# Will this change to a Trainium2 kernel pass its check?

The kernel runs 3 model parts in a row (fnetl, yuan, dsdec) on the 8 cores of one Trainium2 chip. It is written with Tile and Bass and kept as a source tree under src/, which a build step joins into one file. The check builds it, runs it in the instruction-level simulator with the race detector on, and compares the outputs with a reference. The source before the change passes.

## The change

~~~diff
--- a/src/common/arena.py
+++ b/src/common/arena.py
@@ -1,3 +1,4 @@
+import math
 from dataclasses import dataclass
 from concourse import mybir
 SBUF_BYTES = 212_800
@@ -18,9 +19,9 @@
         for d in self.shape[1:]:
             n *= d
         return -(-n // ALIGN) * ALIGN
-def place(bufs):
+def fit(bufs):
     placed = []
-    for b in sorted((b for b in bufs if not b.on), key=lambda b: (b.born, -(b.dies - b.born), -b.bytes)):
+    for b in bufs:
         rivals = sorted((o for o in placed if o.born <= b.dies and b.born <= o.dies), key=lambda o: o.offset)
         at = 0
         for o in rivals:
@@ -28,9 +29,22 @@
                 break
             at = max(at, o.offset + o.bytes)
         b.offset = at
-        assert at + b.bytes <= SBUF_BYTES, f"{b.name}: {b.bytes} bytes do not fit at step {b.born} (at {at})"
         placed.append(b)
-    return {b.name: b for b in bufs}
+    return max(b.offset + b.bytes for b in placed)
+def place(bufs):
+    own = [b for b in bufs if not b.on]
+    size = [math.sqrt(b.bytes) * (b.dies - b.born + 2) for b in own]
+    best, seed = SBUF_BYTES + 1, 1
+    for attempt in range(400):
+        keys = []
+        for s in size:
+            seed = seed * 1103515245 + 12345 & 0x7FFFFFFF
+            keys.append(s * (1 + attempt / 200 * (seed / 0x7FFFFFFF - 0.5)))
+        used = fit([b for _, b in sorted(zip(keys, own), key=lambda x: (-x[0], x[1].name))])
+        if used <= SBUF_BYTES:
+            return {b.name: b for b in bufs}
+        best = min(best, used)
+    raise AssertionError(f"the buffers do not fit: {best} bytes at best")
 class Arena:
     def __init__(self, pool, bufs):
         self.pool, self.plan, self.live = pool, place(bufs), {}
--- a/src/common/kit.py
+++ b/src/common/kit.py
@@ -8,6 +8,10 @@
         self.ex = None
         self.stream = Stream(self, loads)
         self.evacs = 0
+    def warm(self, us, bank=7):
+        ps = self.ps.take(bank)
+        for _ in range(int(us / 0.22)):
+            self.nc.tensor.matmul(ps[:, :], self.ident[:], self.sb["zeros"][:], start=True, stop=True)
     def evac(self, out, in_, scale=None):
         self.evacs += 1
         if self.evacs % 2:
--- a/src/common/setup.py
+++ b/src/common/setup.py
@@ -9,6 +9,7 @@
     return [
         Buf("ident", (P, P), BF16, 0, end),
         Buf("select", (P, len(TILES), HALF), BF16, 0, STEP["over"]),
+        Buf("zeros", (P, 512), BF16, 0, end),
         Buf("minus_half", (P, 1), F32, 0, end),
         Buf("ones", (P, P), F32, 0, end),
         *(Buf(f"land.{name}", (P, n), BF16, 0, end, landing=True) for name, n in LANDINGS.items()),
@@ -17,13 +18,13 @@
         Buf("mean_of", (CORES, P), F32, 0, end),
     ]
 def clear(k):
+    k.ident = k.sb["ident"]
+    consts.identity(k.nc, k.ident[:])
     for name in ("thin0", "thin1"):
-        k.nc.gpsimd.memset(k.sb["land." + name][:], 0.0)
+        k.nc.vector.memset(k.sb["land." + name][:], 0.0)
 def run(k):
     nc = k.nc
-    ident = k.sb["ident"]
-    consts.identity(nc, ident[:])
-    k.ident = ident
+    nc.gpsimd.memset(k.sb["zeros"][:], 0.0)
     nc.vector.memset(k.sb["minus_half"][:], -0.5)
     nc.vector.memset(k.sb["ones"][:], 1.0)
     nc.vector.memset(k.sb["one_bf"][:], 1.0)
--- a/src/common/stream.py
+++ b/src/common/stream.py
@@ -1,16 +1,29 @@
 from dataclasses import dataclass
+RING = 24
+DMA = 16
 @dataclass
 class Load:
     buf: str
-    dst: object
-    src: object
+    parts: object
     step: int
 class Stream:
     def __init__(self, kit, loads):
-        self.kit, self.loads = kit, list(loads)
+        self.kit, self.loads, self.turn = kit, list(loads), 0
+        self.ring = [kit.tc.alloc_semaphore(f"stream{i}") for i in range(RING)]
     def pump(self, step):
-        nc = self.kit.nc
+        kit, batch = self.kit, []
         while self.loads and self.loads[0].step <= step:
-            load = self.loads.pop(0)
-            nc.sync.dma_start(out=load.dst(self.kit.sb[load.buf]), in_=load.src(self.kit.ins))
+            batch.append(self.loads.pop(0))
+        while batch:
+            now, batch = batch[:RING], batch[RING:]
+            done = {}
+            with kit.tc.tile_critical(name=f"stream_{self.turn}", done=done):
+                for load in now:
+                    sem = self.ring[self.turn % RING]
+                    self.turn += 1
+                    tile = kit.sb[load.buf]
+                    parts = load.parts(tile, kit.ins)
+                    for dst, src in parts:
+                        kit.nc.sync.dma_start(out=dst, in_=src).then_inc(sem, DMA)
+                    done[(sem, DMA * len(parts))] = [tile]
 
--- a/src/common/vectors.py
+++ b/src/common/vectors.py
@@ -45,9 +45,9 @@
         nc.scalar.dma_start(out=vrow[r.row : r.row + r.rows, r.at : r.at + r.cols], in_=src)
 def load_own(k):
     name, n = OWN
-    pid = k.nc.sync.partition_id()
+    pid = k.nc.scalar.partition_id()
     src = k.ins[name][:].rearrange("(k p) -> k p", p=P)
-    k.nc.sync.dma_start(out=k.sb["vecs"][TOTAL - n : TOTAL, :], in_=src[k.bass.ds(pid * n, n), :])
+    k.nc.scalar.dma_start(out=k.sb["vecs"][TOTAL - n : TOTAL, :], in_=src[k.bass.ds(pid * n, n), :])
 def columns(k):
     nc, cols = k.nc, k.sb["cols"]
     ps = k.ps.flip((0, 1))
@@ -80,12 +80,13 @@
     five = slice(0, 5)
     for h in range(2):
         cols = slice(512 * h, 512 * h + 512)
-        for i, pick in enumerate((0, 3, 4)):
-            spread(k, k.sb["f.bc"][:, i, cols], [(five, pick)], cols, 2 + (3 * h + i) % 4)
-        spread(k, k.sb["f.bias"][:, cols], [(five, 1), (five, 2)], cols, 6 + h)
+        affine = k.sb["f.affine2"]
+        for i, out in enumerate((k.sb["f.gain1"][:, cols], affine[:, 0, cols], affine[:, 1, cols])):
+            spread(k, out, [(five, (0, 3, 4)[i])], cols, 2 + (3 * h + i) % 4)
+        spread(k, k.sb["f.bias"][:, cols], [(five, 1), (five, 2)], cols, 4 + h)
     spread(k, k.sb["y.gm"][:], [(slice(32, 36), 0)], slice(0, 512), 2)
     spread(k, k.sb["d.ga"][:], [(slice(64, 68), 0)], slice(0, 512), 3)
     spread(k, k.sb["d.gm"][:], [(slice(64, 68), 0)], slice(512, 1024), 4)
     spread(k, k.sb["d.gc"][:], [(slice(96, 97), 0)], slice(0, 512), 5)
-    spread(k, k.sb["d.cs"][:].rearrange("b i f -> b (i f)"), [(slice(96, 97), 0)], slice(512, 576), 6)
+    spread(k, k.sb["d.cs"][:].rearrange("b i f -> b (i f)"), [(slice(96, 97), 0)], slice(512, 576), 2)
 
--- a/src/dsdec/plan.py
+++ b/src/dsdec/plan.py
@@ -2,9 +2,9 @@
 from src.common.steps import STEP
 from src.common.stream import Load
 from src.common.types import BF16, CORES, F32, P
+from src.yuan.plan import down_parts, tiles
 from src.dsdec.config import CC, HALF, HEADS, KV, LAT, PAD, ROT, ROW, S, SEQS, SI
 BLOCKS = 3
-TAIL = HALF - 2 * P
 ROWS = SEQS * PAD
 def bufs():
     def b(name, shape, dtype, born, dies, landing=False, on=""):
@@ -21,10 +21,10 @@
     return cache + [
         b("x", (P, 512), BF16, "query", "mix"),
         b("wq", (P, 16, HEADS * 192), BF16, "att", "query"),
-        b("wkv", (P, 16, KV), BF16, "att", "query"),
+        b("wkv", (P, 16, KV), BF16, "sum", "query"),
         b("uk", (P, CC, HEADS * P), BF16, "att", "sum"),
         b("ukT", (P, HEADS, LAT), BF16, "sum", "query"),
-        b("uv", (P, CC, HEADS * P), BF16, "att", "mix"),
+        b("uv", (P, CC, HEADS * P), BF16, "sum", "mix"),
         b("turner", (P, P), BF16, "norm1", "query"),
         b("wo", (P, HEADS, 2048), BF16, "query", "mix"),
         b("wgu", (P, 16, 2, 2 * HALF), BF16, "last", "end"),
@@ -68,36 +68,25 @@
     ]
 def loads():
     out = []
-    def load(buf, dst, src, step):
-        out.append(Load("d." + buf, dst, src, STEP[step]))
-    def tiles(name):
-        return lambda ins: ins["dsdec_" + name][:, :].rearrange("(k p) n -> p k n", p=P)
+    def load(buf, parts, step):
+        out.append(Load("d." + buf, parts, STEP[step]))
     def cache(b, step):
         for name in ("lat", "rot"):
-            load(
-                f"{name}{b}",
-                lambda t: t[:],
-                lambda ins, name=name: ins[f"dsdec_{name}_past"][b].rearrange("(p i) c -> p i c", p=P),
-                step,
-            )
-    load("uk", lambda t: t[:], lambda ins: ins["dsdec_w_uk"][:, :, :].rearrange("(k p) h e -> p k (h e)", p=P), "att")
-    load("wq", lambda t: t[:], tiles("w_q"), "att")
-    load("wkv", lambda t: t[:], tiles("w_kv"), "att")
+            past = f"dsdec_{name}_past"
+            load(f"{name}{b}", lambda t, ins, past=past: [(t[:], ins[past][b].rearrange("(p i) c -> p i c", p=P))], step)
+    def heads(name):
+        return lambda t, ins: [(t[:], ins["dsdec_" + name][:, :, :].rearrange("(k p) h e -> p k (h e)", p=P))]
+    def whole(name):
+        return lambda t, ins: [(t[:], tiles(ins["dsdec_" + name][:, :]))]
+    load("uk", heads("w_uk"), "att")
+    load("wq", whole("w_q"), "att")
     cache(0, "o")
     cache(1, "o")
-    load("uv", lambda t: t[:], lambda ins: ins["dsdec_w_uv"][:, :, :].rearrange("(k p) h e -> p k (h e)", p=P), "o")
+    load("wkv", whole("w_kv"), "sum")
+    load("uv", heads("w_uv"), "sum")
     cache(2, "query")
-    load("wo", lambda t: t[:], tiles("w_o"), "query")
-    for u in range(2):
-        at = u * HALF
-        load(
-            "wd",
-            lambda t, u=u: t[:, u, :2, :],
-            lambda ins, at=at: ins["dsdec_w_down"][at : at + 2 * P, :].rearrange("(b p) n -> p b n", p=P),
-            "gate",
-        )
-        load("wd", lambda t, u=u: t[:TAIL, u, 2, :], lambda ins, at=at: ins["dsdec_w_down"][at + 2 * P : at + HALF, :], "gate")
-    for i, name in enumerate(("w_gate", "w_up")):
-        load("wgu", lambda t, i=i: t[:, :, i, :], tiles(name), "last")
+    load("wo", whole("w_o"), "query")
+    load("wd", lambda t, ins: down_parts(t, ins["dsdec_w_down"], HALF), "gate")
+    load("wgu", lambda t, ins: [(t[:, :, i, :], tiles(ins["dsdec_" + n][:, :])) for i, n in enumerate(("w_gate", "w_up"))], "last")
     return out
 
--- a/src/fnetl/dft.py
+++ b/src/fnetl/dft.py
@@ -4,12 +4,12 @@
     k.nc.vector.memset(k.sb["f.rows"][32:64, :, :], 0.0)
     k.nc.vector.memset(k.sb["f.xres"][32:64, :], 0.0)
 def own_rows(k):
-    pid = k.nc.sync.partition_id()
+    pid = k.nc.scalar.partition_id()
     x = k.ins["fnetl_x"][:, :].rearrange("(r two) d -> two r d", two=2)
     xres = k.sb["f.xres"]
     from_row = k.bass.ds(pid * HALF, HALF)
-    k.nc.sync.dma_start(out=xres[0:HALF, :], in_=x[1, from_row, :])
-    k.nc.sync.dma_start(out=xres[64:ROWS, :], in_=x[0, from_row, :])
+    k.nc.scalar.dma_start(out=xres[0:HALF, :], in_=x[1, from_row, :])
+    k.nc.scalar.dma_start(out=xres[64:ROWS, :], in_=x[0, from_row, :])
 def tables(k):
     nc, rows, tT = k.nc, k.sb["f.rows"], k.sb["f.tT"]
     for i in range(2):
@@ -23,13 +23,13 @@
         else:
             nc.scalar.mul(out, view, -1.0)
 def positions(k):
-    nc, x, tT, aT = k.nc, k.sb["f.x"], k.sb["f.tT"], k.sb["f.aT"]
+    nc, tT, aT = k.nc, k.sb["f.tT"], k.sb["f.aT"]
     ps = [k.ps.take(b, cols=4 * P) for b in range(2, 6)]
     for t in range(TI):
         for d in range(DK):
             out = ps[d // 2][:, (d % 2) * 256 : (d % 2) * 256 + 2 * ROWS]
             first, last = t == 0 and d % 2 == 0, t == TI - 1 and d % 2 == 1
-            nc.tensor.matmul(out, x[:, t, d * P : (d + 1) * P], tT[:, t, :], start=first, stop=last)
+            nc.tensor.matmul(out, k.sb[f"f.x{t}"][:, d * P : (d + 1) * P], tT[:, t, :], start=first, stop=last)
     for h in range(4):
         view = ps[h][:].rearrange("p (d c) -> p d c", d=2)[:, :, : 2 * ROWS]
         k.evac(aT[:, 2 * h : 2 * h + 2, :], view)
@@ -37,12 +37,12 @@
     nc, aT = k.nc, k.sb["f.aT"]
     ps = [k.ps.take(b, rows=ROWS) for b in (6, 7)]
     for d in range(DK):
-        for i, table in enumerate((k.sb["f.cosd"], k.sb["f.sind"])):
+        for i, table in enumerate((k.sb[f"f.cosd{d // 2}"], k.sb[f"f.sind{d // 2}"])):
             for h in range(2):
                 nc.tensor.matmul(
                     ps[h][:, :],
                     aT[:, d, i * ROWS : (i + 1) * ROWS],
-                    table[:, d, h * 512 : (h + 1) * 512],
+                    table[:, d % 2, h * 512 : (h + 1) * 512],
                     start=d == 0 and i == 0,
                     stop=d == DK - 1 and i == 1,
                 )
--- a/src/fnetl/handover.py
+++ b/src/fnetl/handover.py
@@ -2,10 +2,10 @@
 from src.common.types import BF16, P
 from src.fnetl.config import D, DK, EPS, HALF
 def send(k, banks):
-    nc, y, src, small = k.nc, k.sb["f.y.odd"], k.sb["f.over"], k.sb["f.small"]
+    nc, y, src, small = k.nc, k.sb["f.y"], k.sb["f.over"], k.sb["f.small"]
     own = slice(0, HALF)
     norm, rows = small[own, 32:33], small[own, 34:35]
-    norms.mean_square(nc, k.sb["f.v2.odd"][own, :], y[own, :], norm, D**-0.5)
+    norms.mean_square(nc, k.sb["f.v2"][own, :], y[own, :], norm, D**-0.5)
     ps = k.ps.flip(banks[:1])
     for d in range(DK):
         nc.tensor.transpose(ps[:, d * HALF : (d + 1) * HALF], y[own, d * P : (d + 1) * P], k.ident[own, own])
--- a/src/fnetl/mlp.py
+++ b/src/fnetl/mlp.py
@@ -12,7 +12,7 @@
         ps = k.ps.next(banks)
         for d in range(DK):
             nc.tensor.matmul(ps[:, :TOKENS], w[:, d, m * P : (m + 1) * P], x1T[:, :, d, :], start=d == 0, stop=d == DK - 1)
-        bias = k.cols["fnetl_b_m0up"][:, m : m + 1]
+        bias = k.sb["f.bup"][:, m : m + 1]
         for out, in_ in zip(by_tile(hT[:, m, :]), by_core(ps[:, :TOKENS])):
             nc.scalar.activation(out, in_, ACT.Gelu_apprx_tanh, bias=bias)
         yield 1.1
--- a/src/fnetl/norm1.py
+++ b/src/fnetl/norm1.py
@@ -1,6 +1,6 @@
 from src.common import norms
-from src.common.types import ACT, ALU, P
-from src.fnetl.config import BASE, DK, EPS, HALF, ROWS
+from src.common.types import ALU, P
+from src.fnetl.config import BASE, DK, EPS, HALF, HK, ROWS
 def run(k, mixed):
     nc, v, xhat = k.nc, k.sb["f.v"], k.sb["f.xhat"]
     mean, rstd = norms.added_stats(k, v[:], [m[:, :] for m in mixed], k.sb["f.xres"], k.sb["f.small"][:ROWS, 0:16], EPS)
@@ -8,8 +8,10 @@
     for cols in (slice(0, half), slice(half, 2 * half)):
         nc.vector.tensor_scalar(xhat[:, cols], v[:, cols], mean, rstd, op0=ALU.subtract, op1=ALU.mult)
     ps = turned(k)
+    view = ps[:, : DK * ROWS].rearrange("p (d r) -> p d r", d=DK)
+    for copy, (i, base) in zip((nc.vector.tensor_copy, nc.scalar.copy), enumerate(BASE.values())):
+        copy(k.sb["f.src1"][:, i], view[:, :, base : base + HALF])
     for par in BASE:
-        gained(k, ps, par)
         send(k, par)
     residual(k, mean, rstd)
 def turned(k):
@@ -18,19 +20,25 @@
     for d in range(DK):
         k.nc.tensor.transpose(ps[:, d * ROWS : (d + 1) * ROWS], xhat[:, d * P : (d + 1) * P], k.ident[:ROWS, :ROWS])
     return ps
-def gained(k, ps, par):
-    nc, src = k.nc, k.sb["f.src1"][:, list(BASE).index(par)]
+def fold(k, bank):
+    nc, w, gain = k.nc, k.sb["f.wup"], k.cols["fnetl_g_a0"]
+    bias = k.sb["f.bup"]
+    shift = k.sb["f.shift"]
+    nc.vector.tensor_copy(shift[:], k.cols["fnetl_b_a0"])
+    ps = k.ps.take(bank, cols=HK)
+    for m in range(HK):
+        for d in range(DK):
+            nc.tensor.matmul(ps[:, m : m + 1], w[:, d, m * P : (m + 1) * P], shift[:, d : d + 1], start=d == 0, stop=d == DK - 1)
+    nc.vector.tensor_tensor(bias[:], ps[:, :], k.cols["fnetl_b_m0up"], op=ALU.add)
     for d in range(DK):
-        gain, bias = k.cols["fnetl_g_a0"][:, d : d + 1], k.cols["fnetl_b_a0"][:, d : d + 1]
-        own = ps[:, d * ROWS + BASE[par] : d * ROWS + BASE[par] + HALF]
         if d % 2:
-            nc.scalar.activation(src[:, d, :], own, ACT.Identity, bias=bias, scale=gain)
+            nc.scalar.mul(w[:, d, :], w[:, d, :], gain[:, d : d + 1])
         else:
-            nc.vector.tensor_scalar(src[:, d, :], own, gain, bias, op0=ALU.mult, op1=ALU.add)
+            nc.vector.tensor_scalar_mul(w[:, d, :], w[:, d, :], gain[:, d : d + 1])
 def send(k, par):
     k.ex.gather(k.sb["f.x1T." + par][:], k.sb["f.src1"][:, list(BASE).index(par)], "R p k t -> S p R k t")
 def residual(k, mean, rstd):
     v, res = k.sb["f.v"], k.sb["f.res"]
-    norms.centered_gain(k.nc, res[:], v[:], mean, k.sb["f.bc"][:, 0, :])
+    norms.centered_gain(k.nc, res[:], v[:], mean, k.sb["f.gain1"][:])
     norms.scaled_bias(k.nc, res[:], res[:], rstd, k.sb["f.bias"][:])
 
--- a/src/fnetl/norm2.py
+++ b/src/fnetl/norm2.py
@@ -14,17 +14,18 @@
     return out
 def run(k, par, parts):
     nc, rows = k.nc, own(par)
-    v, y, res, small, bc = (k.sb["f." + n] for n in ("v2." + par, "y." + par, "res", "small", "bc"))
+    v, y, res, small, affine = (k.sb["f." + n] for n in ("v2", "y", "res", "small", "affine2"))
     mean, rstd = norms.added_stats(k, v[rows, :], parts, res[rows, :], small[rows, 16:32], EPS)
-    norms.centered_gain(nc, v[rows, :], v[rows, :], mean, bc[rows, 1, :])
-    norms.scaled_bias(nc, y[rows, :], v[rows, :], rstd, bc[rows, 2, :])
+    norms.centered_gain(nc, v[rows, :], v[rows, :], mean, affine[rows, 0, :])
+    norms.scaled_bias(nc, y[rows, :], v[rows, :], rstd, affine[rows, 1, :])
 def landings(nc):
     return {par: nc.dram_tensor("f_out_" + par, [8, HALF, D], BF16) for par in BASE}
 def store(k, par):
-    y, landing = k.sb["f.y." + par], k.out_landings[par]
-    k.ex.gather(landing[:, :, :], y[own(par), :], "R q d -> S R q d")
+    k.ex.gather(k.out_landings[par][:, :, :], k.sb["f.y"][own(par), :], "R q d -> S R q d")
+def output(k):
     rows = k.outs[0][:, :].rearrange("(r q two) d -> two r q d", q=HALF, two=2)
-    k.nc.sync.dma_start(out=rows[1 if par == "odd" else 0], in_=landing[:, :, :])
+    for par in BASE:
+        k.nc.sync.dma_start(out=rows[1 if par == "odd" else 0], in_=k.out_landings[par][:, :, :])
 def even(k, banks):
     run(k, "even", sums(k, "even", banks))
     yield 1.4
--- a/src/fnetl/plan.py
+++ b/src/fnetl/plan.py
@@ -4,27 +4,31 @@
 from src.common.types import BF16, F32, P
 from src.fnetl.config import BASE, DK, HALF, HK, ROWS, T, TI, TILES, TOKENS
 X1 = {"odd": "land.bulk0", "even": "land.thin0"}
-X2 = {"odd": "land.bulk1", "even": "land.thin1"}
+X2 = {"odd": "land.bulk1", "even": "land.bulk0"}
 def bufs():
     def b(name, shape, dtype, born, dies, on=""):
         return Buf("f." + name, shape, dtype, STEP[born], STEP[dies], on=on)
     out = [
         b("rows", (ROWS, 2, T), BF16, "start", "dft"),
-        b("x", (P, TI, 1024), BF16, "start", "dft"),
+        *(b(f"x{i}", (P, 1024), BF16, "start", "dft") for i in range(TI)),
         b("xres", (ROWS, 1024), BF16, "start", "norm1"),
         b("tT", (P, TI, 2 * ROWS), BF16, "start", "dft"),
         b("aT", (P, DK, 2 * ROWS), BF16, "dft", "dft"),
-        b("cosd", (P, DK, 1024), BF16, "start", "dft"),
-        b("sind", (P, DK, 1024), BF16, "start", "dft"),
-        b("bc", (ROWS, 3, 1024), BF16, "start", "over"),
+        *(b(f"{n}{i}", (P, 2, 1024), BF16, "start", "dft") for n in ("cosd", "sind") for i in range(DK // 2)),
+        b("gain1", (ROWS, 1024), BF16, "start", "norm1"),
+        b("affine2", (ROWS, 2, 1024), BF16, "start", "o"),
         b("bias", (ROWS, 1024), F32, "start", "norm1"),
         b("wup", (P, DK, 512), BF16, "start", "down"),
         b("wdn", (P, HK, 1024), BF16, "start", "norm2"),
         b("v", (ROWS, 1024), F32, "norm1", "norm1"),
         b("xhat", (ROWS, 1024), BF16, "norm1", "norm1"),
-        b("res", (ROWS, 1024), F32, "norm1", "over"),
+        b("res", (ROWS, 1024), F32, "norm1", "o"),
         b("src1", (P, 2, DK, HALF), BF16, "norm1", "down"),
-        b("small", (P, 64), F32, "norm1", "over"),
+        b("small", (P, 64), F32, "norm1", "o"),
+        b("bup", (P, HK), F32, "dft", "down"),
+        b("shift", (P, DK), BF16, "dft", "norm1"),
+        b("v2", (ROWS, 1024), F32, "norm2", "o"),
+        b("y", (ROWS, 1024), BF16, "norm2", "o"),
         b("over", (P, 200), F32, "norm2", "over"),
         b("diag", (HALF, HALF), F32, "norm2", "over"),
     ]
@@ -34,33 +38,30 @@
             b("hT." + par, (P, HK, TOKENS), BF16, "up", "norm2"),
             b("part." + par, (P, len(TILES), 1024), BF16, "down", "over"),
             b("recv." + par, (P, len(TILES), 1024), BF16, "start", "over", on=X2[par]),
-            b("v2." + par, (ROWS, 1024), F32, "norm2", "over"),
-            b("y." + par, (ROWS, 1024), BF16, "norm2", "over"),
         ]
     return out
 def rows_of(ap, parity):
     return ap.rearrange("(r two) d -> two r d", two=2)[parity]
 def loads():
     out = []
-    def load(buf, dst, src, step="start"):
-        out.append(Load("f." + buf, dst, src, STEP[step]))
-    for i, table in enumerate(("fnetl_cos_t", "fnetl_sin_t")):
-        for par, base in BASE.items():
-            load(
-                "rows",
-                lambda t, base=base, i=i: t[base : base + HALF, i, :],
-                lambda ins, table=table, par=par: rows_of(ins[table][:, :], 1 if par == "odd" else 0),
-            )
+    def load(buf, parts):
+        out.append(Load("f." + buf, parts, STEP["start"]))
+    def own_tables(t, ins):
+        tables = enumerate((ins["fnetl_cos_t"], ins["fnetl_sin_t"]))
+        return [
+            (t[base : base + HALF, i, :], rows_of(table[:, :], 1 if par == "odd" else 0))
+            for i, table in tables
+            for par, base in BASE.items()
+        ]
+    load("rows", own_tables)
     for i in range(TI):
-        load("x", lambda t, i=i: t[:, i, :], lambda ins, i=i: ins["fnetl_x"][i * P : (i + 1) * P, :])
-    for k in range(0, DK, 2):
+        load(f"x{i}", lambda t, ins, i=i: [(t[:], ins["fnetl_x"][i * P : (i + 1) * P, :])])
+    for i in range(DK // 2):
         for buf, table in (("cosd", "fnetl_cos_d"), ("sind", "fnetl_sin_d")):
-            load(
-                buf,
-                lambda t, k=k: t[:, k : k + 2, :],
-                lambda ins, k=k, table=table: ins[table][k * P : (k + 2) * P, :].rearrange("(k p) e -> p k e", p=P),
-            )
-    load("wup", lambda t: t[:], lambda ins: ins["fnetl_w_m0up"][:, :].rearrange("(k p) n -> p k n", p=P))
-    load("wdn", lambda t: t[:], lambda ins: ins["fnetl_w_m0down"][:, :].rearrange("(k p) n -> p k n", p=P))
+            load(f"{buf}{i}", lambda t, ins, i=i, table=table: [(t[:], tiles(ins[table][2 * i * P : 2 * (i + 1) * P, :]))])
+    load("wup", lambda t, ins: [(t[:], tiles(ins["fnetl_w_m0up"][:, :]))])
+    load("wdn", lambda t, ins: [(t[:], tiles(ins["fnetl_w_m0down"][:, :]))])
     return out
+def tiles(ap):
+    return ap.rearrange("(k p) n -> p k n", p=P)
 
--- a/src/schedule.py
+++ b/src/schedule.py
@@ -18,6 +18,8 @@
         k.bass, k.filler = bass, order.Filler()
         k.out_landings = {**norm2.landings(k.nc), **bulk_mlp.landings(k.nc)}
         landings = k.sb.landings() + [t[:, :, :] for t in k.out_landings.values()]
+        dft.pads(k)
+        k.stream.pump(STEP["start"])
         setup.clear(k)
         with exchange.opened(tc, landings) as k.ex, tc.manual_schedule():
             begin(k)
@@ -25,8 +27,6 @@
             yuan(k)
             dsdec(k)
 def begin(k):
-    dft.pads(k)
-    k.stream.pump(STEP["start"])
     vectors.load(k)
     dft.own_rows(k)
     vectors.load_own(k)
@@ -34,40 +34,43 @@
     dft.tables(k)
     dft.positions(k)
     vectors.columns(k)
+def fnet(k):
+    mixed = dft.features(k)
     vectors.run(k)
-def fnet(k):
-    norm1.run(k, dft.features(k))
+    norm1.fold(k, 2)
+    norm1.run(k, mixed)
     k.stream.pump(STEP["norm1"])
     prepare.masks(k)
     prepare.swap(k)
     cache.pads(k)
     cache.rotation(k)
+    prepare.tables(k, 1)
+    prepare.fold(k)
     order.run(mlp.up(k, "odd", (0, 1, 2, 3)))
+    k.stream.pump(STEP["down"])
     order.run(mlp.down(k, "odd", (0, 1, 2, 3)))
     order.run(mlp.up(k, "even", FILL))
+    parts = norm2.sums(k, "odd", (0, 1))
+    norm2.run(k, "odd", parts)
     k.filler.add("down.even", mlp.down(k, "even", FILL))
-    parts = norm2.sums(k, "odd", (0, 1))
     k.filler.fill(3.5)
-    norm2.run(k, "odd", parts)
     handover.send(k, (2, 3))
     k.filler.finish("down.even")
-    prepare.tables(k, 0)
-    prepare.fold(k)
-    k.filler.add("norm2.even", norm2.even(k, (4, 5)))
-    k.filler.finish("norm2.even")
-    norm2.store(k, "odd")
+    k.warm(3)
 def yuan(k):
-    k.stream.pump(STEP["qkv"])
     qkv.run(k)
     k.stream.pump(STEP["att"])
     attend.last_scores(k, 0)
     scored = attend.bulk_scores(k, (4, 5))
+    k.filler.add("norm2.even", norm2.even(k, (6, 7)))
     attend.last_mix(k, (1, 2))
     thin_path.project(k, 3)
     attend.bulk_softmax(k, scored)
     k.stream.pump(STEP["o"])
     order.run(attend.bulk_mix(k, scored, (6, 7, 4, 5)))
+    k.filler.finish("norm2.even")
     order.run(bulk_o.project(k, FILL))
+    norm2.store(k, "odd")
     x2 = thin_path.attended(k, 0)
     thin_path.mlp(k, x2, (1, 2, 3))
     k.stream.pump(STEP["sum"])
@@ -79,15 +82,14 @@
     thin_path.finish(k, 0)
     query.run(k, (0, 1, 2, 3))
     k.stream.pump(STEP["query"])
-    thin_path.store(k)
     order.run(cache.turn_cache(k, 2, FILL))
     order.run(bulk_mlp.token_norms(k, (4, 5)))
     k.filler.add("gate_up", bulk_mlp.gate_up(k, FILL))
     newtoken.run(k, 3)
     dsdec_attend.queries(k, 0)
     scored = dsdec_attend.scores(k, 1)
+    total = dsdec_attend.soften(k, *scored)
     k.filler.fill(3)
-    total = dsdec_attend.soften(k, *scored)
     dsdec_attend.flip(k, (0, 3))
     dsdec_attend.mix(k, total, 1)
     k.filler.fill(3)
@@ -96,6 +98,8 @@
     k.filler.finish("gate_up")
     k.stream.pump(STEP["gate"])
     k.stream.pump(STEP["last"])
+    norm2.output(k)
+    thin_path.store(k)
     rstd = finish.attended(k, (0, 1, 2))
     k.filler.add("down", bulk_mlp.down(k, FILL))
     k.filler.finish("down")
--- a/src/yuan/plan.py
+++ b/src/yuan/plan.py
@@ -4,16 +4,15 @@
 from src.common.types import BF16, CORES, F32, P
 from src.yuan.config import BULK, DK, HALF, HEADS, SLOT, T, TILES
 BLOCKS = 3
-TAIL = HALF - 2 * P
 def bufs():
     def b(name, shape, dtype, born, dies, landing=False, on=""):
         return Buf("y." + name, shape, dtype, STEP[born], STEP[dies], landing, on)
     return [
         b("w3", (P, DK, 3, 256), BF16, "norm1", "qkv"),
-        b("whigh", (P, DK, 3, 256), BF16, "norm1", "over"),
-        b("tmp", (P, 2, 768), F32, "norm2", "over"),
-        b("cs", (P, 3, 2, P), BF16, "norm1", "over"),
-        b("csT", (P, 2, T), F32, "norm2", "qkv"),
+        b("whigh", (P, DK, 3, 256), BF16, "norm1", "norm1"),
+        b("tmp", (P, 2, 768), F32, "norm1", "norm1"),
+        b("cs", (P, 3, 2, P), BF16, "norm1", "norm1"),
+        b("csT", (P, 2, T), F32, "norm1", "qkv"),
         b("swap", (P, P), BF16, "norm1", "qkv"),
         b("rope", (P, 3, T), F32, "qkv", "o"),
         b("plain", (P, 2, T), BF16, "qkv", "qkv"),
@@ -31,7 +30,7 @@
         b("mixT", (P, HEADS, T), BF16, "att", "o"),
         b("wo", (P, HEADS, 2048), BF16, "norm1", "o"),
         b("wgu", (P, 2 * DK, 2, 2 * HALF), BF16, "norm1", "gate"),
-        b("wd", (P, 2, BLOCKS, 2048), BF16, "qkv", "last"),
+        b("wd", (P, 2, BLOCKS, 2048), BF16, "down", "last"),
         b("gm", (P, 512), BF16, "start", "mlp"),
         b("part1", (P, 512), BF16, "o", "o"),
         b("recv1", (P, CORES, 512), BF16, "start", "mlp", on="land.thin0"),
@@ -48,54 +47,46 @@
         b("resT", (P, 2, T), BF16, "qkv", "sum"),
         b("partb", (P, 16, BULK), BF16, "o", "sum"),
         b("partd", (P, 16, BULK), BF16, "last", "end"),
-        b("recvb", (P, CORES, 2, BULK), BF16, "start", "sum", on="land.bulk0"),
+        b("recvb", (P, CORES, 2, BULK), BF16, "start", "sum", on="land.bulk1"),
         b("x2T", (P, 2, BULK), F32, "sum", "end"),
         b("x2g", (P, 2, BULK), BF16, "sum", "query"),
         b("sq", (P, 2, BULK), BF16, "sum", "sum"),
         b("ssrow", (1, BULK), F32, "sum", "query"),
         b("ss", (CORES, BULK), F32, "start", "attend", True),
-        b("xall", (P, CORES, 2, BULK), BF16, "start", "gate", on="land.bulk1"),
+        b("xall", (P, CORES, 2, BULK), BF16, "start", "gate", on="land.bulk0"),
         b("tok", (P, 4), F32, "attend", "attend"),
         b("diag", (P, 3, P), F32, "attend", "attend"),
         b("r2", (P, BULK), F32, "attend", "gate"),
         b("gs", (P, 2, 2, BULK), BF16, "attend", "gate"),
         b("hb", (P, 2 * BLOCKS, BULK), BF16, "attend", "last"),
-        b("recvd", (P, CORES, 2, BULK), BF16, "start", "end", on="land.bulk0"),
+        b("recvd", (P, CORES, 2, BULK), BF16, "start", "end", on="land.bulk1"),
         b("y1T", (P, 2, BULK), BF16, "end", "end"),
         b("rows", (P, 3, 256), BF16, "end", "end"),
     ]
 def loads():
     out = []
-    def load(buf, dst, src, step="norm1"):
-        out.append(Load("y." + buf, dst, src, STEP[step]))
-    def tiles(name, rows=slice(None)):
-        return lambda ins: ins["yuan_" + name][rows, :].rearrange("(k p) n -> p k n", p=P)
-    for buf, half in (("w3", 0), ("whigh", 1)):
-        for i, name in enumerate(("w_q", "w_k", "w_v")):
-            load(buf, lambda t, i=i: t[:, :, i, :], tiles(name, slice(half * 1024, half * 1024 + 1024)))
-    for i, name in enumerate(("cos", "sin")):
-        load(
-            "cs",
-            lambda t, i=i: t[:, :2, i, :64],
-            lambda ins, name=name: ins["yuan_" + name][: 2 * P, :].rearrange("(t p) f -> p t f", p=P),
-        )
-        load("cs", lambda t, i=i: t[: T - 2 * P, 2, i, :64], lambda ins, name=name: ins["yuan_" + name][2 * P :, :])
-    load("wo", lambda t: t[:], tiles("w_o"))
-    for i, name in enumerate(("w_gate", "w_up")):
-        load("wgu", lambda t, i=i: t[:, :, i, :], tiles(name))
+    def load(buf, parts, step="norm1"):
+        out.append(Load("y." + buf, parts, STEP[step]))
+    def qkv(half):
+        rows = slice(half * DK * P, (half + 1) * DK * P)
+        return lambda t, ins: [(t[:, :, i, :], tiles(ins["yuan_" + n][rows, :])) for i, n in enumerate(("w_q", "w_k", "w_v"))]
+    def rotary(t, ins):
+        tables = [(i, ins["yuan_" + n]) for i, n in enumerate(("cos", "sin"))]
+        full = [(t[:, :2, i, :64], table[: 2 * P, :].rearrange("(t p) f -> p t f", p=P)) for i, table in tables]
+        return full + [(t[: T - 2 * P, 2, i, :64], table[2 * P :, :]) for i, table in tables]
+    load("w3", qkv(0))
+    load("whigh", qkv(1))
+    load("cs", rotary)
+    load("wo", lambda t, ins: [(t[:], tiles(ins["yuan_w_o"][:, :]))])
+    load("wgu", lambda t, ins: [(t[:, :, i, :], tiles(ins["yuan_" + n][:, :])) for i, n in enumerate(("w_gate", "w_up"))])
+    load("wd", lambda t, ins: down_parts(t, ins["yuan_w_down"], HALF), "down")
+    return out
+def tiles(ap):
+    return ap.rearrange("(k p) n -> p k n", p=P)
+def down_parts(t, w, half):
+    out = []
     for u in range(2):
-        at = u * HALF
-        load(
-            "wd",
-            lambda t, u=u: t[:, u, :2, :],
-            lambda ins, at=at: ins["yuan_w_down"][at : at + 2 * P, :].rearrange("(b p) n -> p b n", p=P),
-            "qkv",
-        )
-        load(
-            "wd",
-            lambda t, u=u: t[:TAIL, u, 2, :],
-            lambda ins, at=at: ins["yuan_w_down"][at + 2 * P : at + HALF, :],
-            "qkv",
-        )
+        full = w[u * half : u * half + 2 * P, :].rearrange("(b p) n -> p b n", p=P)
+        out += [(t[:, u, :2, :], full), (t[: half - 2 * P, u, 2, :], w[u * half + 2 * P : (u + 1) * half, :])]
     return out
 
~~~

## Review

The diff reorders the calls in src/schedule.py: stream.pump moves before exchange.opened, vectors.run moves after dft.features, and new calls of warm and fold appear. The question is what order the current schedule gives these calls and how the pools are set up around them.

~~~text
$ cat -n src/schedule.py | sed -n '1,80p'
1	from concourse import bass
2	from src.common import exchange, order, setup, vectors
3	from src.common.kit import Kit
4	from src.common.steps import STEP
5	from src.dsdec import attend as dsdec_attend
6	from src.dsdec import cache, finish, newtoken, query
7	from src.dsdec import plan as dsdec_plan
8	from src.fnetl import dft, handover, mlp, norm1, norm2
9	from src.fnetl import plan as fnetl_plan
10	from src.yuan import attend, bulk_mlp, bulk_o, prepare, qkv, thin_path
11	from src.yuan import plan as yuan_plan
12	FILL = (4, 5, 6, 7)
13	def run(tc, ins, outs):
14	    bufs = setup.bufs() + vectors.bufs() + fnetl_plan.bufs() + yuan_plan.bufs() + dsdec_plan.bufs()
15	    loads = fnetl_plan.loads() + yuan_plan.loads() + dsdec_plan.loads()
16	    with tc.sbuf_pool(name="arena", bufs=1) as sbuf, tc.psum_pool(name="banks", bufs=1) as psum:
17	        k = Kit(tc, ins, outs, sbuf, psum, bufs, loads)
18	        k.bass, k.filler = bass, order.Filler()
19	        k.out_landings = {**norm2.landings(k.nc), **bulk_mlp.landings(k.nc)}
20	        landings = k.sb.landings() + [t[:, :, :] for t in k.out_landings.values()]
21	        setup.clear(k)
22	        with exchange.opened(tc, landings) as k.ex, tc.manual_schedule():
23	            begin(k)
24	            fnet(k)
25	            yuan(k)
26	            dsdec(k)
27	def begin(k):
28	    dft.pads(k)
29	    k.stream.pump(STEP["start"])
30	    vectors.load(k)
31	    dft.own_rows(k)
32	    vectors.load_own(k)
33	    setup.run(k)
34	    dft.tables(k)
35	    dft.positions(k)
36	    vectors.columns(k)
37	    vectors.run(k)
38	def fnet(k):
39	    norm1.run(k, dft.features(k))
40	    k.stream.pump(STEP["norm1"])
41	    prepare.masks(k)
42	    prepare.swap(k)
43	    cache.pads(k)
44	    cache.rotation(k)
45	    order.run(mlp.up(k, "odd", (0, 1, 2, 3)))
46	    order.run(mlp.down(k, "odd", (0, 1, 2, 3)))
47	    order.run(mlp.up(k, "even", FILL))
48	    k.filler.add("down.even", mlp.down(k, "even", FILL))
49	    parts = norm2.sums(k, "odd", (0, 1))
50	    k.filler.fill(3.5)
51	    norm2.run(k, "odd", parts)
52	    handover.send(k, (2, 3))
53	    k.filler.finish("down.even")
54	    prepare.tables(k, 0)
55	    prepare.fold(k)
56	    k.filler.add("norm2.even", norm2.even(k, (4, 5)))
57	    k.filler.finish("norm2.even")
58	    norm2.store(k, "odd")
59	def yuan(k):
60	    k.stream.pump(STEP["qkv"])
61	    qkv.run(k)
62	    k.stream.pump(STEP["att"])
63	    attend.last_scores(k, 0)
64	    scored = attend.bulk_scores(k, (4, 5))
65	    attend.last_mix(k, (1, 2))
66	    thin_path.project(k, 3)
67	    attend.bulk_softmax(k, scored)
68	    k.stream.pump(STEP["o"])
69	    order.run(attend.bulk_mix(k, scored, (6, 7, 4, 5)))
70	    order.run(bulk_o.project(k, FILL))
71	    x2 = thin_path.attended(k, 0)
72	    thin_path.mlp(k, x2, (1, 2, 3))
73	    k.stream.pump(STEP["sum"])
74	    order.run(bulk_o.attended(k, (4, 5, 6)))
75	    order.run(cache.turn_up_keys(k, FILL))
76	    order.run(cache.turn_cache(k, 0, FILL))
77	    order.run(cache.turn_cache(k, 1, FILL))
78	def dsdec(k):
79	    thin_path.finish(k, 0)
80	    query.run(k, (0, 1, 2, 3))
~~~

Line 39 of src/schedule.py calls features as an argument of norm1.run, after vectors.run at line 37; the change holds the features result across vectors.run. Following k.ps.take in the diff's warm and fold, the question is which banks spread and columns take, and whether every bank that spread uses stays off the ones features holds.

~~~text
$ cat -n src/common/vectors.py | sed -n '1,80p'
1	from dataclasses import dataclass
2	from src.common.arena import Buf
3	from src.common.steps import STEP
4	from src.common.types import BF16, F32, GROUP, P
5	@dataclass
6	class Row:
7	    name: str
8	    row: int
9	    rows: int = 1
10	    at: int = 0
11	    cols: int = 1024
12	ROWS = [
13	    *(Row("fnetl_" + n, i) for i, n in enumerate(("g_a0", "b_a0", "b_m0down", "g_b0", "b_b0"))),
14	    Row("yuan_g_m", 32, 4, 0, 512),
15	    Row("dsdec_g_a", 64, 4, 0, 512),
16	    Row("dsdec_g_m", 64, 4, 512, 512),
17	    Row("dsdec_g_c", 96, 1, 0, 512),
18	    Row("dsdec_cos", 96, 1, 512, 32),
19	    Row("dsdec_sin", 96, 1, 544, 32),
20	]
21	COLUMNS = [("fnetl_g_a0", 8), ("fnetl_b_a0", 8), ("fnetl_b_m0up", 4), ("yuan_g_a", 16), ("dsdec_cos", 1), ("dsdec_sin", 1)]
22	OWN = ("yuan_g_m", 2)
23	TOTAL = sum(n for _, n in COLUMNS) + OWN[1]
24	def bufs():
25	    end = STEP["end"]
26	    return [
27	        Buf("vrow", (P, 1024), BF16, 0, STEP["norm1"]),
28	        Buf("vsel", (P, 5, P), BF16, 0, STEP["norm1"]),
29	        Buf("vecs", (TOTAL, P), BF16, 0, STEP["dft"]),
30	        Buf("cols", (P, TOTAL), F32, 0, end),
31	    ]
32	def load(k):
33	    nc, vrow, vecs = k.nc, k.sb["vrow"], k.sb["vecs"]
34	    at = 0
35	    for name, n in COLUMNS:
36	        src, dst = k.ins[name][:].flatten(), vecs[at : at + n, :]
37	        if name.startswith("dsdec"):
38	            dst, src = dst.rearrange("k (c p) -> k c p", p=32), src.partition_broadcast(4).unsqueeze(0)
39	        else:
40	            src = src.rearrange("(k p) -> k p", p=P)
41	        nc.scalar.dma_start(out=dst, in_=src)
42	        at += n
43	    for r in ROWS:
44	        src = k.ins[r.name][:].flatten().rearrange("(k c) -> k c", c=r.cols)
45	        nc.scalar.dma_start(out=vrow[r.row : r.row + r.rows, r.at : r.at + r.cols], in_=src)
46	def load_own(k):
47	    name, n = OWN
48	    pid = k.nc.sync.partition_id()
49	    src = k.ins[name][:].rearrange("(k p) -> k p", p=P)
50	    k.nc.sync.dma_start(out=k.sb["vecs"][TOTAL - n : TOTAL, :], in_=src[k.bass.ds(pid * n, n), :])
51	def columns(k):
52	    nc, cols = k.nc, k.sb["cols"]
53	    ps = k.ps.flip((0, 1))
54	    nc.tensor.transpose(ps[:, :TOTAL], k.sb["vecs"][:, :], k.ident[:TOTAL, :TOTAL])
55	    nc.vector.tensor_copy(cols[:], ps[:, :TOTAL])
56	    k.cols, at = {}, 0
57	    for name, n in COLUMNS:
58	        k.cols[name] = cols[:, at : at + n]
59	        at += n
60	    k.cols[OWN[0] + " own"] = cols[:, at : at + OWN[1]]
61	    for half in range(P // 64):
62	        upper = k.cols["dsdec_sin"][half * 64 + 32 : half * 64 + 64, :]
63	        nc.vector.tensor_scalar_mul(upper, upper, -1.0)
64	def selectors(k):
65	    nc, vsel, ident = k.nc, k.sb["vsel"], k.ident
66	    nc.vector.tensor_copy(vsel[:5], ident[:5, :5].unsqueeze(2).to_broadcast([5, 5, P]))
67	    for first in (32, 64):
68	        rows = slice(first, first + 4)
69	        out = vsel[rows, 0, :].rearrange("p (j i) -> p j i", i=GROUP)
70	        nc.vector.tensor_copy(out, ident[rows, rows].unsqueeze(2).to_broadcast([4, 4, GROUP]))
71	    nc.vector.tensor_copy(vsel[96:97, 0, :], ident[96:97, 96:97].to_broadcast([1, P]))
72	def spread(k, out, picks, cols, bank):
73	    rows = out.shape[0]
74	    ps = k.ps.take(bank, cols=cols.stop - cols.start)
75	    for i, (r, pick) in enumerate(picks):
76	        lhsT = k.sb["vsel"][r, pick, :rows]
77	        k.nc.tensor.matmul(ps[:rows, :], lhsT, k.sb["vrow"][r, cols], start=i == 0, stop=i == len(picks) - 1)
78	    k.evac(out, ps[:rows, :])
79	def run(k):
80	    five = slice(0, 5)
~~~

The earlier results and the diff gave the call order and the banks passed to spread, but not the code behind k.ps. This search lists src/common/banks.py: how are take, next and flip defined, and how do they allocate a tile?

~~~text
$ grep -rnE . src/common/banks.py
1:from src.common.types import BANK, BF16, F32, P
2:class Banks:
3:    def __init__(self, pool):
4:        self.pool, self.serial, self.turns = pool, 0, {}
5:    def take(self, bank, cols=512, dtype=F32, rows=P, banks=1):
6:        assert cols * (4 if dtype == F32 else 2) <= BANK * banks
7:        self.serial += 1
8:        name = f"ps{bank}_{self.serial}"
9:        return self.pool.tile([rows, cols], dtype, name=name, tag=name, offset=bank * BANK)
10:    def ring(self, *banks):
11:        turn = self.turns[banks] = self.turns.get(banks, -1) + 1
12:        return banks[turn % len(banks)]
13:    def next(self, banks, **kw):
14:        return self.take(self.ring(*banks), **kw)
15:    def flip(self, banks, cols=1024, rows=P):
16:        return self.take(self.ring(*banks), cols=cols, dtype=BF16, rows=rows)
~~~

banks.py line 9 takes each PSUM tile at bank times BANK, and vectors.py line 74 takes the bank given per spread; features' banks 6 and 7 in the diff stay clear of the changed spread banks 2 to 5. The question is how the arena allocates SBUF tiles, since place now chooses the offsets by another rule.

~~~text
$ cat -n src/common/arena.py | sed -n '1,75p'
1	from dataclasses import dataclass
2	from concourse import mybir
3	SBUF_BYTES = 212_800
4	ALIGN = 64
5	@dataclass
6	class Buf:
7	    name: str
8	    shape: tuple
9	    dtype: object
10	    born: int
11	    dies: int
12	    landing: bool = False
13	    on: str = ""
14	    offset: int = -1
15	    @property
16	    def bytes(self):
17	        n = mybir.dt.size(self.dtype)
18	        for d in self.shape[1:]:
19	            n *= d
20	        return -(-n // ALIGN) * ALIGN
21	def place(bufs):
22	    placed = []
23	    for b in sorted((b for b in bufs if not b.on), key=lambda b: (b.born, -(b.dies - b.born), -b.bytes)):
24	        rivals = sorted((o for o in placed if o.born <= b.dies and b.born <= o.dies), key=lambda o: o.offset)
25	        at = 0
26	        for o in rivals:
27	            if at + b.bytes <= o.offset:
28	                break
29	            at = max(at, o.offset + o.bytes)
30	        b.offset = at
31	        assert at + b.bytes <= SBUF_BYTES, f"{b.name}: {b.bytes} bytes do not fit at step {b.born} (at {at})"
32	        placed.append(b)
33	    return {b.name: b for b in bufs}
34	class Arena:
35	    def __init__(self, pool, bufs):
36	        self.pool, self.plan, self.live = pool, place(bufs), {}
37	    def open(self, name):
38	        if name not in self.live:
39	            b = self.plan[name]
40	            self.live[name] = self.view(b) if b.on else self.pool.tile(list(b.shape), b.dtype, name=name, tag=name, offset=b.offset)
41	        return self.live[name]
42	    def view(self, b):
43	        base, n = self.open(b.on), 1
44	        for d in b.shape[1:]:
45	            n *= d
46	        flat = base[: b.shape[0], :n]
47	        names = [f"d{i}" for i in range(1, len(b.shape))]
48	        sizes = dict(zip(names[1:], b.shape[2:]))
49	        return flat.rearrange(f"p ({' '.join(names)}) -> p {' '.join(names)}", **sizes)
50	    __getitem__ = open
51	    def landings(self):
52	        return [self.open(b.name)[:] for b in self.plan.values() if b.landing]
~~~

The diff's pump relies on tile_critical with a done mapping and on 24 ring semaphores reused by turn. Which lines in the library define tile_critical and done?

~~~text
$ grep -rnE 'tile_critical|done\b' lib/concourse
(library or docs, not printed)
~~~

The earlier lines did not show the exchange. The diff moves landings between bulk0, bulk1 and thin1, reorders the gathers, and puts the memsets of setup.clear on another engine, so the question is who increments and who waits in exchange.py.

~~~text
$ cat -n src/common/exchange.py | sed -n '1,80p'
1	from contextlib import contextmanager
2	from src.common.types import ALL
3	SEMS = 40
4	class Exchange:
5	    def __init__(self, cc):
6	        self.cc, self.free = cc, list(cc.sems)
7	    def gather(self, dst, src, pattern):
8	        self.send([(dst, src)], repeat=pattern)
9	    def scatter(self, dst, src, pattern):
10	        self.send([(dst, src)], rearrange=pattern)
11	    def send(self, pairs, **pattern):
12	        arrived = self.free.pop(0)
13	        inc = sum(self.cc.remote_dma_broadcast_einops(dst, src, remote_sem=arrived, **pattern) for dst, src in pairs)
14	        self.cc.wait_inc(arrived, inc, acquire=[dst for dst, _ in pairs])
15	@contextmanager
16	def opened(tc, landings):
17	    with tc.collective(replica_groups=ALL, sems=SEMS, shared_outs=landings) as cc:
18	        yield Exchange(cc)
~~~

exchange.py lines 7 to 14 take a fresh semaphore per send from 40, so gathers do not share counts. arena.py line 40 allocates on first use at a planned offset. The search pointed to tile_rust.pyi line 849 for tile_critical; the question is how done counts a reused semaphore (24 ring entries).

~~~text
$ cat -n lib/concourse/tile_rust.pyi | sed -n '845,915p'
(library or docs, not printed)
~~~

Lines printed so far did not show the step numbers or the uses of tiles with shortened lives. Following born and dies in the diff, the search asks where whigh, tmp, cs, csT, small, res, v2, y, uv and wkv are used, and how STEP is defined.

~~~text
$ grep -rnE 'whigh|y\.tmp|"y\.cs|csT|"small"|f\.small|f\.res|f\.y|f\.v2|"res"|f\.bc|d\.uv|d\.wkv|vsel|vrow|f\.over|STEP =|"norm1",|enumerate\(' src
src/common/setup.py:47:    for j, (first, n) in enumerate(TILES):
src/common/steps.py:2:STEP = {name: i for i, name in enumerate(ORDER)}
src/common/vectors.py:13:    *(Row("fnetl_" + n, i) for i, n in enumerate(("g_a0", "b_a0", "b_m0down", "g_b0", "b_b0"))),
src/common/vectors.py:27:        Buf("vrow", (P, 1024), BF16, 0, STEP["norm1"]),
src/common/vectors.py:28:        Buf("vsel", (P, 5, P), BF16, 0, STEP["norm1"]),
src/common/vectors.py:33:    nc, vrow, vecs = k.nc, k.sb["vrow"], k.sb["vecs"]
src/common/vectors.py:45:        nc.scalar.dma_start(out=vrow[r.row : r.row + r.rows, r.at : r.at + r.cols], in_=src)
src/common/vectors.py:65:    nc, vsel, ident = k.nc, k.sb["vsel"], k.ident
src/common/vectors.py:66:    nc.vector.tensor_copy(vsel[:5], ident[:5, :5].unsqueeze(2).to_broadcast([5, 5, P]))
src/common/vectors.py:69:        out = vsel[rows, 0, :].rearrange("p (j i) -> p j i", i=GROUP)
src/common/vectors.py:71:    nc.vector.tensor_copy(vsel[96:97, 0, :], ident[96:97, 96:97].to_broadcast([1, P]))
src/common/vectors.py:75:    for i, (r, pick) in enumerate(picks):
src/common/vectors.py:76:        lhsT = k.sb["vsel"][r, pick, :rows]
src/common/vectors.py:77:        k.nc.tensor.matmul(ps[:rows, :], lhsT, k.sb["vrow"][r, cols], start=i == 0, stop=i == len(picks) - 1)
src/common/vectors.py:83:        for i, pick in enumerate((0, 3, 4)):
src/common/vectors.py:84:            spread(k, k.sb["f.bc"][:, i, cols], [(five, pick)], cols, 2 + (3 * h + i) % 4)
src/common/thin_mlp.py:15:    for b, (at, n) in enumerate(blocks(half)):
src/common/thin_mlp.py:23:    parts = [(u, b, n) for u in range(2) for b, (_, n) in enumerate(blocks(half))]
src/common/thin.py:22:        for g, w in enumerate(columns(kt)):
src/common/norms.py:14:    for c, part in enumerate(parts):
src/build.py:94:                home, new = self.resolve(n.id, at)
src/fnetl/norm1.py:6:    mean, rstd = norms.added_stats(k, v[:], [m[:, :] for m in mixed], k.sb["f.xres"], k.sb["f.small"][:ROWS, 0:16], EPS)
src/fnetl/norm1.py:33:    v, res = k.sb["f.v"], k.sb["f.res"]
src/fnetl/norm1.py:34:    norms.centered_gain(k.nc, res[:], v[:], mean, k.sb["f.bc"][:, 0, :])
src/fnetl/handover.py:5:    nc, y, src, small = k.nc, k.sb["f.y.odd"], k.sb["f.over"], k.sb["f.small"]
src/fnetl/handover.py:8:    norms.mean_square(nc, k.sb["f.v2.odd"][own, :], y[own, :], norm, D**-0.5)
src/fnetl/norm2.py:8:    for h, bank in enumerate(banks):
src/fnetl/norm2.py:10:        for j, (_, n) in enumerate(TILES):
src/fnetl/norm2.py:17:    v, y, res, small, bc = (k.sb["f." + n] for n in ("v2." + par, "y." + par, "res", "small", "bc"))
src/fnetl/norm2.py:24:    y, landing = k.sb["f.y." + par], k.out_landings[par]
src/fnetl/mlp.py:22:    for j, (first, n) in enumerate(TILES):
src/fnetl/plan.py:23:        b("v", (ROWS, 1024), F32, "norm1", "norm1"),
src/fnetl/plan.py:24:        b("xhat", (ROWS, 1024), BF16, "norm1", "norm1"),
src/fnetl/plan.py:25:        b("res", (ROWS, 1024), F32, "norm1", "over"),
src/fnetl/plan.py:26:        b("src1", (P, 2, DK, HALF), BF16, "norm1", "down"),
src/fnetl/plan.py:27:        b("small", (P, 64), F32, "norm1", "over"),
src/fnetl/plan.py:47:    for i, table in enumerate(("fnetl_cos_t", "fnetl_sin_t")):
src/fnetl/dft.py:40:        for i, table in enumerate((k.sb["f.cosd"], k.sb["f.sind"])):
src/dsdec/query.py:5:    wq, wkv = k.sb["d.wq"], k.sb["d.wkv"]
src/dsdec/query.py:22:    k.ex.scatter(sb["d.kvrow"][:], sb["d.kvn"][96 + FIRST :, :], "R (S b) n -> S b R n")
(82 lines in all)
~~~

Still open are the order and lives of tiles in the moved Yuan calls. The diff passes bank 1 to prepare.tables and calls prepare.fold before mlp.up; the question is which tiles and banks prepare.py touches and on which engines.

~~~text
$ cat -n src/yuan/prepare.py | sed -n '1,70p'
1	from src.common.types import ALU, P
2	from src.yuan.config import DK, MASKED, T, TILES
3	def fold(k):
4	    nc, w3, high, tmp, gain = k.nc, k.sb["y.w3"], k.sb["y.whigh"], k.sb["y.tmp"], k.cols["yuan_g_a"]
5	    for d in range(DK):
6	        low, part = flat(w3[:, d]), tmp[:, d % 2, :]
7	        nc.scalar.mul(part, low, gain[:, d : d + 1])
8	        nc.vector.scalar_tensor_tensor(low, flat(high[:, d]), gain[:, DK + d : DK + d + 1], part, op0=ALU.mult, op1=ALU.add)
9	def flat(ap):
10	    return ap.rearrange("p m n -> p (m n)")
11	def tables(k, bank):
12	    nc, cs, csT = k.nc, k.sb["y.cs"], k.sb["y.csT"]
13	    for tile, n in ((slice(0, 2), P), (slice(2, 3), T - 2 * P)):
14	        nc.gpsimd.tensor_copy(cs[:n, tile, :, 64:], cs[:n, tile, :, :64])
15	    ps = k.ps.flip((bank,))
16	    for i in range(2):
17	        for tile, (at, n) in enumerate(TILES):
18	            nc.tensor.transpose(ps[:, i * T + at : i * T + at + n], cs[:n, tile, i, :], k.ident[:n, :n])
19	    for i in range(2):
20	        nc.vector.tensor_copy(csT[:, i, :], ps[:, i * T : (i + 1) * T])
21	def masks(k):
22	    nc, mask = k.nc, k.sb["y.mask"]
23	    nc.gpsimd.memset(mask[:], 0.0)
24	    for rows, cols in ((slice(0, P), slice(0, P)), (slice(0, 64), slice(P, P + 64)), (slice(64, P), slice(P, P + 64))):
25	        view = mask[rows, cols]
26	        nc.gpsimd.affine_select(
27	            out=view, in_=view, pattern=[[-1, view.shape[1]]], compare_op=ALU.is_ge, fill=MASKED, base=0, channel_multiplier=1
28	        )
29	def swap(k):
30	    nc, sw = k.nc, k.sb["y.swap"]
31	    nc.vector.tensor_scalar_mul(sw[:, :64], k.ident[:, 64:], -1.0)
32	    nc.vector.tensor_copy(sw[:, 64:], k.ident[:, :64])
~~~

The stub at line 849 gives no rule for reused ring semaphores, so their counts stay open. prepare.py showed that fold and tables finish with y.whigh, y.tmp and y.cs before the new pump of down. The diff moves norm2.even into attention, while setup.py keeps select until STEP over: does norm2.sums read select?

~~~text
$ cat -n src/fnetl/norm2.py | sed -n '1,36p'
1	from src.common import norms
2	from src.common.types import BF16
3	from src.fnetl.config import BASE, D, EPS, HALF, TILES
4	def own(par):
5	    return slice(BASE[par], BASE[par] + HALF)
6	def sums(k, par, banks):
7	    recv, out = k.sb["f.recv." + par], []
8	    for h, bank in enumerate(banks):
9	        ps = k.ps.take(bank)
10	        for j, (_, n) in enumerate(TILES):
11	            rhs = recv[: 8 * n, j, h * 512 : (h + 1) * 512]
12	            k.nc.tensor.matmul(ps[own(par), :], k.select[: 8 * n, j, :], rhs, start=j == 0, stop=j == len(TILES) - 1)
13	        out.append(ps[own(par), :])
14	    return out
15	def run(k, par, parts):
16	    nc, rows = k.nc, own(par)
17	    v, y, res, small, bc = (k.sb["f." + n] for n in ("v2." + par, "y." + par, "res", "small", "bc"))
18	    mean, rstd = norms.added_stats(k, v[rows, :], parts, res[rows, :], small[rows, 16:32], EPS)
19	    norms.centered_gain(nc, v[rows, :], v[rows, :], mean, bc[rows, 1, :])
20	    norms.scaled_bias(nc, y[rows, :], v[rows, :], rstd, bc[rows, 2, :])
21	def landings(nc):
22	    return {par: nc.dram_tensor("f_out_" + par, [8, HALF, D], BF16) for par in BASE}
23	def store(k, par):
24	    y, landing = k.sb["f.y." + par], k.out_landings[par]
25	    k.ex.gather(landing[:, :, :], y[own(par), :], "R q d -> S R q d")
26	    rows = k.outs[0][:, :].rearrange("(r q two) d -> two r q d", q=HALF, two=2)
27	    k.nc.sync.dma_start(out=rows[1 if par == "odd" else 0], in_=landing[:, :, :])
28	def even(k, banks):
29	    run(k, "even", sums(k, "even", banks))
30	    yield 1.4
31	    store(k, "even")
32	    yield 0.1
~~~

Yes: norm2.py line 12 reads k.select for both parities, and the diff runs the even sums only after attention scores. The question is whether k.select is the tile select that setup.py frees at over, who else uses it, and where over stands in the step order.

~~~text
$ grep -rnE '\bselect\b|ORDER|"over",|^    "|"(qkv|att)", "|LANDINGS|filler\.(fill|add|finish)|alloc_semaphore|SEMS' src
src/schedule.py:48:    k.filler.add("down.even", mlp.down(k, "even", FILL))
src/schedule.py:50:    k.filler.fill(3.5)
src/schedule.py:53:    k.filler.finish("down.even")
src/schedule.py:56:    k.filler.add("norm2.even", norm2.even(k, (4, 5)))
src/schedule.py:57:    k.filler.finish("norm2.even")
src/schedule.py:85:    k.filler.add("gate_up", bulk_mlp.gate_up(k, FILL))
src/schedule.py:89:    k.filler.fill(3)
src/schedule.py:93:    k.filler.fill(3)
src/schedule.py:96:    k.filler.finish("gate_up")
src/schedule.py:100:    k.filler.add("down", bulk_mlp.down(k, FILL))
src/schedule.py:101:    k.filler.finish("down")
src/common/setup.py:6:LANDINGS = {"thin0": 4096, "thin1": 4096, "bulk0": 4736, "bulk1": 4736}
src/common/setup.py:11:        Buf("select", (P, len(TILES), HALF), BF16, 0, STEP["over"]),
src/common/setup.py:14:        *(Buf(f"land.{name}", (P, n), BF16, 0, end, landing=True) for name, n in LANDINGS.items()),
src/common/setup.py:45:    nc, select = k.nc, k.sb["select"]
src/common/setup.py:46:    nc.vector.memset(select[:], 0.0)
src/common/setup.py:48:        consts.modulo(nc, select[: 8 * n, j, first : first + n], k.ident[: 8 * n, :], n)
src/common/setup.py:49:    k.select = select
src/common/steps.py:1:ORDER = "start dft norm1 up down norm2 over qkv att o mlp sum query attend mix gate last end".split()
src/common/steps.py:2:STEP = {name: i for i, name in enumerate(ORDER)}
src/common/exchange.py:3:SEMS = 40
src/common/exchange.py:17:    with tc.collective(replica_groups=ALL, sems=SEMS, shared_outs=landings) as cc:
src/build.py:24:    """Names that these statements bind in their own scope."""
src/fnetl/config.py:14:    "fnetl_cos_t": (SPLIT, None),
src/fnetl/config.py:15:    "fnetl_sin_t": (SPLIT, None),
src/fnetl/config.py:16:    "fnetl_w_m0up": (None, SPLIT),
src/fnetl/config.py:17:    "fnetl_b_m0up": (SPLIT,),
src/fnetl/config.py:18:    "fnetl_w_m0down": (SPLIT, None),
src/fnetl/norm2.py:12:            k.nc.tensor.matmul(ps[own(par), :], k.select[: 8 * n, j, :], rhs, start=j == 0, stop=j == len(TILES) - 1)
src/fnetl/plan.py:28:        b("over", (P, 200), F32, "norm2", "over"),
src/fnetl/plan.py:36:            b("recv." + par, (P, len(TILES), 1024), BF16, "start", "over", on=X2[par]),
src/dsdec/config.py:15:    "dsdec_w_q": (None, SPLIT),
src/dsdec/config.py:16:    "dsdec_w_kv": (None, SPLIT),
src/dsdec/config.py:17:    "dsdec_lat_past": (SPLIT, None, None),
src/dsdec/config.py:18:    "dsdec_rot_past": (SPLIT, None, None),
src/dsdec/config.py:19:    "dsdec_w_uk": (None, SPLIT, None),
src/dsdec/config.py:20:    "dsdec_w_uv": (None, SPLIT, None),
src/dsdec/config.py:21:    "dsdec_w_o": (SPLIT, None),
src/dsdec/config.py:22:    "dsdec_w_gate": (None, SPLIT),
src/dsdec/config.py:23:    "dsdec_w_up": (None, SPLIT),
(66 lines in all)
~~~

steps.py puts over before qkv, att and o, and setup.py lines 11 and 45 to 49 make k.select the tile that dies at over, so its late read depends on placement. banks 6 and 7 are closed by vectors.py. The question is what the documents say of done counts, reused semaphores and overlapping offsets.

~~~text
$ grep -rnE 'done=|offset=|overlap.*(tile|offset)|tile.*overlap' docs
(library or docs, not printed)
~~~

The Tile page says done values count from a section's entry and that sections may share a semaphore, so the ring of 24 is closed; a tile at an overlapping offset waits for the earlier one's users. Placement of select was not computed and stays open. The question for the run is whether the open placement and order survive.

## Verdict

1. The change packs SBUF by weight, loads through 24 ring semaphores, spreads vectors after dft.features, folds the gain into f.wup, and delays norm2.even into attention.
2. PSUM: features holds banks 6 and 7 until norm1.run. Before, vectors.run finished first (schedule.py 37-39). Now spread takes only the passed bank (vectors.py 74, banks.py 5-9), and the diff passes 2 to 5, fold 2. Closed for these; the bank of norm1.turned was not read.
3. Ring: done values count from the entry of each section, so sections may take turns on one semaphore of the ring. Closed on that point.
4. Exchange: each send pops its own semaphore (exchange.py 12-14). The even parts now land on bulk0 over x1T.odd; a sender reads the odd parts in sums before the down.even filler runs, and those likely follow each receiver's up. Likely ordered.
5. y.whigh, y.tmp and y.cs end in prepare.fold and tables, which now run before the pump of down. Closed on the lines read.
6. The heaviest open risk: select is freed at over (setup.py 11), but norm2.sums reads it (norm2.py 12) for even after att tiles open. A tile on its bytes would wait for that later read. Its offset was not computed, and it likely has few bytes, so this is weighed as open and less likely than a clean placement. The kernel likely passes.

Forecast: passes.

## The check

~~~text
tile_stack_fnetl_yuan_dsdec.py: 38 modules, 1602 lines
Relative error of output 0 in the simulator: 2.918e-03
Relative error of output 1 in the simulator: 5.871e-03
Relative error of output 2 in the simulator: 6.569e-03
1 passed
~~~

## What the pass rests on

The check passed, so the open placement of select did no harm in this run. The diff changes the f.bias banks from 6 plus h to 4 plus h while features is held. The search of docs pointed to 02-tile.md line 48: what follows when an older tile on the bytes is read again?

~~~text
$ cat -n docs/trainium-docs/programming-models/02-tile.md | sed -n '46,66p'
(library or docs, not printed)
~~~

This search is to find the changed line for f.bias in the tree as it now stands: what is its exact text?

~~~text
$ grep -rnE 'f\.bias' src
src/common/vectors.py:86:        spread(k, k.sb["f.bias"][:, cols], [(five, 1), (five, 2)], cols, 4 + h)
src/fnetl/norm1.py:43:    norms.scaled_bias(k.nc, res[:], res[:], rstd, k.sb["f.bias"][:])
~~~

The page says that the first write of an overlapping tile waits for the last use of the earlier tile. The grep gave vectors.py line 86 as the f.bias line, now on 4 plus h. The question is whether bank 6, held by the features result, makes that wait unfulfillable.

The choice of banks 4 and 5 for the f.bias spread in src/common/vectors.py line 86 keeps the DFT result alive in banks 6 and 7. vectors.run now stands between dft.features and norm1.run. With 6 plus h, the matmul into bank 6 must wait for the last use of the features tile, yet that use is in norms.added_stats, issued later. The manual order keeps the later spread matmuls behind this one on PE and some of their evacuations ahead of norms.added_stats on VectorE, so Tile's scheduler should find a deadlock at the build.

~~~diff
--- a/src/common/vectors.py
+++ b/src/common/vectors.py
@@ -83,7 +83,7 @@
         affine = k.sb["f.affine2"]
         for i, out in enumerate((k.sb["f.gain1"][:, cols], affine[:, 0, cols], affine[:, 1, cols])):
             spread(k, out, [(five, (0, 3, 4)[i])], cols, 2 + (3 * h + i) % 4)
-        spread(k, k.sb["f.bias"][:, cols], [(five, 1), (five, 2)], cols, 4 + h)
+        spread(k, k.sb["f.bias"][:, cols], [(five, 1), (five, 2)], cols, 6 + h)
     spread(k, k.sb["y.gm"][:], [(slice(32, 36), 0)], slice(0, 512), 2)
     spread(k, k.sb["d.ga"][:], [(slice(64, 68), 0)], slice(0, 512), 3)
     spread(k, k.sb["d.gm"][:], [(slice(64, 68), 0)], slice(512, 1024), 4)
~~~

Likely a deadlock at the build: Tile's scheduler should report that the tile on bank 6 from spread waits for the release of the features tile on the same bank, and the 8 cores should never run.

~~~text
tile_stack_fnetl_yuan_dsdec.py: 38 modules, 1602 lines
E   concourse.bass_interp.DeadlockException: Deadlock detected!
E   Tile ps6_13_345 (needed by I-346, InstMatmult from src/common/vectors.py:77) is waiting for a slot of tag 'ps6_13' (without tag= or offset=, a tile's tag is its name) of pool 'banks' (bufs=1); live tiles on the bytes of that tag's free slots: ps6_8_299.
E   If tiles on the same bytes must be live at the same time, give one of them other bytes, for example with offset= or a larger ring window.
Core 0 deadlocked waiting for tile slot ps6_13_345 (space=PSUM, bytes=262144, tag=Some("ps6_13_banks_98")) in I-346
(cores stuck: [0]; every core's waits and its program are in check.log)
1 failed
~~~

## Why

In the changed src/schedule.py, vectors.run stands between dft.features, which takes banks 6 and 7, and norm1.run, which reads that result. The f.bias spread in src/common/vectors.py now uses banks 4 and 5, and the check passed. The second run changed only that line back to 6 + h: Tile's scheduler stopped the build, with ps6_13_345, needed by the matmul at line 77, waiting while ps6_8_299 was live on its bytes. The runs do not isolate the exchange order or the placement of select, which norm2.sums still reads for even after STEP over. In these versions, the f.bias spread on banks 6 and 7 held when issued before dft.features took them and failed when issued between that and norm1.run, where banks 4 and 5 held.

Read before the verdict: src/schedule.py:1-80, src/common/vectors.py:1-80, src/common/arena.py:1-75, src/common/exchange.py:1-80, lib/concourse/tile_rust.pyi:845-915, src/yuan/prepare.py:1-70, src/fnetl/norm2.py:1-36.
